# Will this change to a Trainium2 kernel pass its check?

The kernel runs 3 model parts in a row (falcon3, mt5d, qwen306) on the 8 cores of one Trainium2 chip. It is written with Tile and Bass and kept as a source tree under src/, which a build step joins into one file. The check builds it, runs it in the instruction-level simulator with the race detector on, and compares the outputs with a reference. The source before the change passes.

## The change

~~~diff
--- a/src/mt5d/cross.py
+++ b/src/mt5d/cross.py
@@ -13,7 +13,7 @@
     at, tokens = part(i)
     bank = k.bank[(0, 1, 2, 7)[i]][:, 0:24 * n * len(tiles)]
     x = p.x[:, at, tokens]
-    y0 = p.y0_all[:, core:core + n, :].rearrange("p r (i n) -> p i r n", i=6)[:, at]
+    y0 = p.h_all[:, core:core + n, :].rearrange("p r (i n) -> p i r n", i=6)[:, at]
     k.V.wait(full)
     x_in = k.V.up(k.dve.tensor_tensor(x.rearrange("p i (r n) -> p i r n", n=24), bank.rearrange("p (i r n) -> p i r n", r=n, n=24), y0, ALU.add))
     k.A.wait(x_in)
--- a/src/mt5d/ffn.py
+++ b/src/mt5d/ffn.py
@@ -1,8 +1,8 @@
 from src.common import norms
-from src.common.kernel import ACT, ALU
+from src.common.kernel import ACT, ALU, ds
 from src.common.tokens import pairs
-from src.mt5d import out
-from src.mt5d.config import DIM, HALVES
+from src.mt5d import out, qkv
+from src.mt5d.config import DIM, OWN
 def gain(k, n):
     return k.c.col("mt5d_g_m").unsqueeze(3).to_broadcast([128, 3, 2, n])
 def first(k, behind):
@@ -39,52 +39,42 @@
                              skip_group_check=True)
     k.V.wait(k.P.up(mm))
     return k.V.up(k.dve.scalar_tensor_tensor(p.next[:], p.l_x[:], c.core[:], o[:, 0:96].rearrange("p (i n) -> p i n", i=6), ALU.mult, ALU.add))
-def stream(k, banks, column, row):
-    p, c, sq = k.m, k.c, []
-    for u, bank in enumerate(banks):
-        b, at = k.bank[bank], slice(2 * u, 2 * u + 2)
-        k.V.wait(k.P.up(out.product(k, out.side_by_side(b, 192, 2 * u), p.wco, p.mix_all[1], (2 * u, 2 * u + 1), 0, 192)))
-        x_in = k.V.up(k.dve.tensor_tensor(p.x[:, at, :], b[:, 0:384].rearrange("p (i n) -> p i n", i=2), p.x[:, at, :], ALU.add))
-        k.A.wait(x_in)
-        for m in range(2):
-            h_in = k.act.activation(p.h[:, 2 * u + m, :], p.x[:, 2 * u + m, :], ACT.Copy, scale=c.col("mt5d_g_m")[:, u, m:m + 1])
-        p.h_in = k.A.up(h_in)
-        k.G.wait(x_in)
-        sq.append(k.G.up(k.pool.tensor_tensor(p.sq[:, at, :], p.x[:, at, :], p.x[:, at, :], ALU.mult)))
-    col, row = k.bank[column], k.bank[row]
-    k.P.wait(*sq)
-    for t, (lo, n) in enumerate(HALVES):
-        for j in range(6):
-            mm = k.pe.matmul(col[0:n, t:t + 1], p.sq[:, j, lo:lo + n], c.ones[:, 0:1], start=t == 0 and j == 0, stop=j == 5, skip_group_check=True)
-    full = k.P.up(mm)
-    r = [p.small[0:n, 17 + t:18 + t] for t, (_, n) in enumerate(HALVES)]
-    ready = [norms.power(k, r[t], col[0:n, t:t + 1], DIM, full)[1] for t, (_, n) in enumerate(HALVES)]
-    for t, (lo, n) in enumerate(HALVES):
-        k.V.wait(ready[t])
-        diag = k.V.up(k.dve.tensor_scalar(p.diag[0:n, t, 0:n], c.ident_f[0:n, 0:n], r[t], None, ALU.mult))
-    k.P.wait(diag)
-    for t, (lo, n) in enumerate(HALVES):
-        mm = k.pe.matmul(row[:, lo:lo + n], c.ones_f[0:n, :], p.diag[0:n, t, 0:n], start=True, stop=True, skip_group_check=True)
-    k.A.wait(k.P.up(mm))
-    p.r_in = k.A.up(k.act.copy(p.inv[:], row[:, 0:192]))
+def own_tokens(k):
+    p, at = k.m, ds(k.rank * OWN, OWN)
+    k.pool.tensor_copy(p.o_mix[:], p.mix_all[1][:, 0:6, at])
+    k.G.up(k.pool.tensor_copy(p.o_x[:], p.x[:, :, at]))
+def own(k, banks):
+    p, c = k.m, k.c
+    a, col, row = (k.bank[i] for i in banks)
+    split = "p (r m) n -> p r m n"
+    k.V.wait(k.P.up(out.product(k, out.side_by_side(a, OWN), p.wco, p.o_mix, range(6), 0, OWN)))
+    x_in = k.V.up(k.dve.tensor_tensor(p.o_x[:], a[:, 0:144].rearrange("p (i n) -> p i n", i=6), p.o_x[:], ALU.add))
+    k.A.wait(x_in)
+    sq = k.A.up(k.act.activation(p.o_sq[:], p.o_x[:], ACT.Square))
+    k.V.wait(x_in)
+    k.V.up(k.dve.tensor_tensor(p.o_g[:].rearrange(split, m=2), p.o_x[:].rearrange(split, m=2), gain(k, OWN), ALU.mult))
+    k.P.wait(sq)
+    for i in range(6):
+        mm = k.pe.matmul(col[0:OWN, 0:1], p.o_sq[:, i, :], c.ones[:, 0:1], start=i == 0, stop=i == 5)
+    r = p.small[0:OWN, 16:17]
+    _, ready = norms.power(k, r, col[0:OWN, 0:1], DIM, k.P.up(mm))
+    k.V.wait(ready)
+    k.P.wait(k.V.up(k.dve.tensor_scalar(p.diag[:], c.ident_f[0:OWN, 0:OWN], r, None, ALU.mult)))
+    k.V.wait(k.P.up(k.pe.matmul(row[:, 0:OWN], c.ones_f[0:OWN, :], p.diag[:], start=True, stop=True)))
+    k.V.up(k.dve.tensor_tensor(p.o_h[:], p.o_g[:], row[:, 0:OWN].unsqueeze(1).to_broadcast([128, 6, OWN]), ALU.mult))
 def products(k, m):
-    p, b = k.m, k.bank[m]
-    k.P.wait(p.h_in)
+    p = k.m
     for i, w in enumerate((p.gate, p.up)):
-        for j in range(6):
-            mm = k.pe.matmul(b[:, 192 * i:192 * i + 192], w[:, j, 128 * m:128 * m + 128], p.h[:, j, :], start=i == 0 and j == 0, stop=j == 5,
-                             skip_group_check=True)
-    return k.P.up(mm)
+        full = qkv.product(k, w[:, :, 128 * m:128 * m + 128], k.bank[m], 192 * i)
+    return full
 def rest(k, full, banks):
     p, acts = k.m, []
-    wide = p.inv[:].unsqueeze(1).to_broadcast([128, 2, 192])
     for m in range(2):
-        k.V.wait(full[m], p.r_in)
-        k.A.wait(k.V.up(k.dve.tensor_tensor(p.g[m][:], k.bank[m][:, 0:384].rearrange("p (i n) -> p i n", i=2), wide, ALU.mult)))
-        acts.append(k.A.up(k.act.activation(p.act[m][:], p.g[m][:, 0, :], ACT.Gelu_apprx_tanh)))
+        k.A.wait(full[m])
+        acts.append(k.A.up(k.act.activation(p.act[m][:], k.bank[m][:, 0:192], ACT.Gelu_apprx_tanh)))
     for m in range(2):
         k.V.wait(acts[m])
-        hid = k.V.up(k.dve.tensor_tensor(p.hid[:, m, :], p.act[m][:], p.g[m][:, 1, :], ALU.mult))
+        hid = k.V.up(k.dve.tensor_tensor(p.hid[:, m, :], p.act[m][:], k.bank[m][:, 192:384], ALU.mult))
     k.P.wait(hid)
     for u, bank in enumerate(banks):
         b = k.bank[bank]
@@ -92,12 +82,12 @@
             for j in range(2):
                 mm = k.pe.matmul(b[:, 192 * (i % 2):192 * (i % 2) + 192], p.down[:, j, pairs(i)], p.hid[:, j, :],
                                  start=i % 2 == 0 and j == 0, stop=j == 1, skip_group_check=True)
-        k.V.wait(k.P.up(mm))
+        full = k.P.up(mm)
+        line, copy = (k.V, k.dve.tensor_copy) if u == 1 else (k.A, k.act.copy)
+        line.wait(full)
         for i in range(2):
-            x = p.x[:, 2 * u + i, :].rearrange("p (s n) -> p s n", s=8)
-            src = b[:, 192 * i:192 * i + 192].rearrange("p (s n) -> p s n", s=8)
-            part = k.dve.scalar_tensor_tensor(p.part[:, :, 2 * u + i, :], x, k.c.core[:], src, ALU.mult, ALU.add)
-        k.V.up(part)
+            part = copy(p.part[:, :, 2 * u + i, :], b[:, 192 * i:192 * i + 192].rearrange("p (s n) -> p s n", s=8))
+        line.up(part)
 def send_next(k):
     k.x.gather(k.m.next_in[:], k.m.next[:].rearrange("p i n -> p (i n)"), "R p f -> S p R f")
 def send(k):
--- a/src/mt5d/plan.py
+++ b/src/mt5d/plan.py
@@ -3,15 +3,15 @@
 class Plan:
     def __init__(self, a):
         self.w_in = {}
-        C = a.region("C", 16)
-        self.mem = C.take("m_mem", [128, 5, 768], BF16, (F_FRONT, F_WO2))
-        self.memT = C.take("m_memT", [128, 6, 640], BF16, (F_FRONT, F_WO2))
+        A = a.region("A", 24, 15)
+        self.mem = A.take("m_mem", [128, 5, 768], BF16, (F_FFN, M_QKV))
+        self.memT = A.take("m_memT", [128, 6, 640], BF16, (F_DOWN, M_QKV))
         A = a.region("A", 0, 24)
         self.wo = A.take("m_wo", [128, 6, 768], BF16, (F_FFN, M_CROSS))
         self.wco = A.take("m_wco", [128, 6, 768], BF16, (M_QKV, M_FFN))
-        self.x = A.take("m_x", [128, 6, 192], F32, (M_MID, Q_FFN))
+        self.x = A.take("m_x", [128, 6, 192], F32, (M_MID, M_FFN))
         self.sq = a.region("A", 45.75).take("m_sq", [128, 6, 192], BF16, (M_MID, M_FFN))
-        self.h = a.region("E", 8).take("m_h", [128, 6, 192], BF16, (M_MID, Q_FFN))
+        self.h = a.region("E", 8).take("m_h", [128, 6, 192], BF16, (M_MID, M_CROSS))
         D = a.region("D")
         for n in ("wck", "wcv", "wq", "wk", "wv", "wcq"):
             setattr(self, n, D.take("m_" + n, [128, 6, 128], BF16, (F_FRONT, M_CROSS)))
@@ -21,7 +21,7 @@
         self.gate = B.take("m_gate", [128, 6, 256], BF16, (F_FFN2, Q_FFN))
         self.up = B.take("m_up", [128, 6, 256], BF16, (F_FFN2, Q_FFN))
         self.down = B.take("m_down", [128, 2, 768], BF16, (F_FFN2, Q_FFN))
-        self.y0_all = B.take("m_y0_all", [128, 8, 144], BF16, (M_QKV, M_CROSS))
+        self.h_all = B.take("m_h_all", [128, 8, 144], BF16, (M_QKV, Q_FFN))
         self.r_all = B.take("m_r_all", [128, 8, 24], F32, (M_QKV, M_FFN))
         self.mix_all = [t.take(f"m_mix_all{i}", [128, 8, 192], BF16, (M_SELF, M_FFN)) for i, t in enumerate((B, D))]
         self.part_in = B.take("m_part_in", [128, 8, 144], BF16, (M_FFN, Q_OUT))
@@ -34,8 +34,11 @@
         self.l_r, self.l_g = (B.take("m_l_" + n, [128, w], F32, (M_FFN, M_FFN)) for n, w in (("r", 16), ("g", 64)))
         self.l_act = B.take("m_l_act", [128, 32], F32, (M_FFN, M_FFN))
         self.l_hid = B.take("m_l_hid", [128, 2, 16], BF16, (M_FFN, M_FFN))
-        self.g = [B.take(f"m_g{i}", [128, 2, 192], F32, (M_FFN, Q_FFN)) for i in range(2)]
         self.act = [B.take(f"m_act{i}", [128, 192], F32, (M_FFN, Q_FFN)) for i in range(2)]
+        self.o_mix = B.take("m_o_mix", [128, 6, 24], BF16, (M_FFN, M_FFN))
+        self.o_x, self.o_g = (B.take("m_o_" + n, [128, 6, 24], F32, (M_CROSS, Q_OUT)) for n in "xg")
+        self.o_sq, self.o_h = (B.take("m_o_" + n, [128, 6, 24], BF16, (M_FFN, Q_FFN)) for n in ("sq", "h"))
+        self.diag = B.take("m_diag", [24, 24], F32, (M_FFN, Q_FFN))
         S = a.region("S", 4, 4)
         live = (F_DOWN2, Q_FFN)
         self.y0 = S.take("m_y0", [128, 6, 24], BF16, live)
@@ -55,7 +58,6 @@
         self.cp = [S.take(f"m_cp{g}", [128, 640], BF16, (M_CROSS, M_CROSS)) for g in range(3)]
         self.cpT = [S.take(f"m_cpT{g}", [128, 5, 128], BF16, (M_CROSS, M_CROSS)) for g in range(3)]
         S = a.region("S", 16, 5)
-        self.diag = S.take("m_diag", [128, 2, 128], F32, (M_FFN, M_OUT))
         self.y1T = S.take("m_y1T", [128, 6, 24], BF16, (M_OUT, Q_OUT))
         self.y1r = S.take("m_y1r", [24, 768], BF16, (M_OUT, Q_OUT))
 
--- a/src/mt5d/qkv.py
+++ b/src/mt5d/qkv.py
@@ -7,14 +7,14 @@
         split = w[:].rearrange("p (r m) n -> p r m n", m=2)
         k.V.wait(*p.w_in[n])
         p.w_in[n] = [k.V.up(k.dve.tensor_tensor(split, split, k.c.col(gain).unsqueeze(3).to_broadcast([128, 3, 2, 128]), ALU.mult))]
-def send(k):
-    k.x.gather(k.m.y0_all[:], k.m.y0[:].rearrange("p i n -> p (i n)"), "R p f -> S p R f")
+def send(k, own):
+    k.x.gather(k.m.h_all[:], own[:].rearrange("p i n -> p (i n)"), "R p f -> S p R f")
 def send_factors(k):
     k.x.gather(k.m.r_all[:], k.m.r[:], "R p f -> S p R f")
 def product(k, w, b, at=0):
     p = k.m
     for j in range(6):
-        mm = k.pe.matmul(b[:, at:at + 192].rearrange("p (r n) -> p r n", r=8), w[:, j, :], p.y0_all[:, :, 24 * j:24 * j + 24],
+        mm = k.pe.matmul(b[:, at:at + 192].rearrange("p (r n) -> p r n", r=8), w[:, j, :], p.h_all[:, :, 24 * j:24 * j + 24],
                          start=at == 0 and j == 0, stop=j == 5, skip_group_check=True)
     return k.P.up(mm)
 def factored(k, out, b, n, full):
--- a/src/mt5d/reduce.py
+++ b/src/mt5d/reduce.py
@@ -1,10 +1,11 @@
 from src.common.arena import BF16
+from src.common.kernel import ALU
 from src.common.products import added
 def run(k, banks):
     p, c = k.m, k.c
     b = k.bank[banks[0]]
     k.V.wait(added(k, b[:, 0:144], lambda s: p.part_in[:, s, :]))
-    total = k.V.up(k.dve.tensor_copy(p.y1T[:], b[:, 0:144].rearrange("p (i n) -> p i n", i=6)))
+    total = k.V.up(k.dve.tensor_tensor(p.y1T[:], b[:, 0:144].rearrange("p (i n) -> p i n", i=6), p.o_x[:], ALU.add))
     b = k.bank[banks[1]].bitcast(BF16)
     k.P.wait(total)
     for i in range(6):
--- a/src/schedule.py
+++ b/src/schedule.py
@@ -27,7 +27,7 @@
         k.sp_rank = k.sp.partition_id()
         k.head = k.sp_rank % m_config.ACTIVE
         load.wo(k)
-        m_load.source(k)
+        load.gate_up(k, 0, "gate")
         k.c.make_rest(k)
         front.run(k)
     attention.send(k, 0)
@@ -37,21 +37,18 @@
     with Section(k):
         k.c.turn_cols(k, k.bank[6])
         front.own_x(k)
-        memory.turn(k, range(5), (0, 4, 7, 2, 5))
+        warm(k, 4, 11)
     for t in range(2):
         with Section(k):
             if t == 0:
                 k.w.hold_sent(p.mix[1])
-                load.gate_up(k, 0, "gate")
                 load.gate_up(k, 0, "up", 0, 1)
             wo.run(k, t)
         wo.send(k, t)
     with Section(k):
         wo.squares(k)
         wo.residual(k)
-        memory.keys(k, (4, 7))
-        memory.values(k, 3, 0, 4, k.A, k.act.copy)
-        memory.values(k, 6, 4, 5, k.V, k.dve.tensor_copy)
+        warm(k, 4, 14)
     wo.send_squares(k)
     wo.send_residual(k)
     with Section(k):
@@ -68,8 +65,8 @@
         down.first(k)
         down.product(k, (4, 5))
         m_load.heads(k)
+        m_load.source(k)
         load.down(k, 1, 4)
-        m_load.plain(k, "wo", "w_o")
     down.send(k)
 def mt5d(k):
     p = k.m
@@ -77,22 +74,25 @@
         qkv.gained(k, ("wq", "wk", "wv"), "mt5d_g_a")
         qkv.gained(k, ("wcq",), "mt5d_g_c")
         down.others(k, 6)
-        down.product(k, (6,))
+        memory.turn(k, (0, 1, 2), (4, 5, 7))
     with Section(k):
         tables(k, LN_EXP)
         p.norm.square(p.y0[:], reduce.add_up(k, 0, 4))
-        down.product(k, (8,), by_dve=True)
-    qkv.send(k)
+        memory.turn(k, (3, 4), (6, 7))
+    qkv.send(k, p.y0)
     with Section(k):
         k.w.hold(p.norm.factors(k.bank[5]))
-        q_load.keys(k, 0, 8)
-        down.product(k, (9,))
+        m_load.plain(k, "wo", "w_o")
+        q_load.keys(k, 0, 4)
+        memory.keys(k, (4, 0))
     qkv.send_factors(k)
     with Section(k):
-        down.product(k, (7, 10))
+        memory.values(k, 6, 0, 4, k.A, k.act.copy)
+        memory.values(k, 2, 4, 5, k.V, k.dve.tensor_copy)
     with Section(k):
         m_attention.run(k)
         k.w.hold(p.mix_in)
+        q_load.keys(k, 4, 8)
         m_load.plain(k, "wco", "w_co")
         m_load.paired(k, "gate", "w_gate")
         m_load.paired(k, "up", "w_up")
@@ -100,8 +100,8 @@
         load.down(k, 2, 4)
     m_attention.send(k, 0)
     with Section(k):
-        k.turner.run(k, 10, (0, 1, 2, 5))
-        down.product(k, (11,))
+        k.turner.run(k, 6, (0, 1, 2))
+        down.product(k, (7, 11), by_dve=True)
         reduce.copy(k)
         q_attention.zeros(k)
         q_qkv.gains(k)
@@ -112,27 +112,32 @@
         q_load.front(k, "kv")
         q_load.values(k, 0, 2)
     m_attention.send(k, 1)
-    down.send_rest(k, 0, 192)
     with Section(k):
-        k.turner.run(k, 6, (4, 5, 6))
-        down.product(k, (12, 13))
+        k.turner.run(k, 7, (4, 5, 6))
+        down.product(k, (6, 8))
     with Section(k):
         k.w.hold(m_ffn.first(k, lambda: tables(k, GELU)))
         q_load.values(k, 2, 8)
     m_ffn.send_next(k)
     with Section(k):
-        m_ffn.stream(k, (4, 5, 6), 0, 3)
+        m_ffn.own_tokens(k)
+        m_ffn.own(k, (4, 5, 6))
         tables(k, LN_EXP)
+    qkv.send(k, p.o_h)
+    with Section(k):
+        down.product(k, (9, 10))
+        k.turner.run(k, 3, (4, 5, 6))
 def qwen306(k):
     p = k.q
     with Section(k):
         q_load.rest(k)
         q_qkv.take_x(k, 4)
+        tiles = [(14, down.fill(k, 14))]
+        q_qkv.run(k, 4, 5, 6, 7)
         units = [m_ffn.products(k, 0)]
-        q_qkv.run(k, 4, 5, 6, 7)
+        q_attention.scores(k, 4, 5, 6)
         units.append(m_ffn.products(k, 1))
-        q_attention.scores(k, 4, 5, 6)
-        tiles = [(i, down.fill(k, i)) for i in (14, 15)]
+        tiles.append((15, down.fill(k, 15)))
         q_attention.turned(k, 4, 5, 6)
         q_attention.mixed(k, 4)
         q_ffn.parts(k, p.wo, p.mix, 2, 7, p.part[0], p.mix_in, p.w_in["wo"])
@@ -144,9 +149,10 @@
         m_ffn.rest(k, units, (4, 5, 6))
         for i, full in tiles:
             down.move(k, i, k.bank[i % 4], full)
+        down.product(k, (12, 13))
         tables(k, LN_EXP)
     m_ffn.send(k)
-    down.send_rest(k, 192, 368)
+    down.send_rest(k, 0, 368)
     with Section(k):
         p.x_in = q_ffn.total(k, p.sum1, 5, p.x, p.x0)
         p.norm.begin(p.x[:], "qwen306_g_m", p.x_in, p.h)
@@ -180,7 +186,7 @@
     m.norm = Columns(k, m_config.TILES, m_config.OWN, m_config.DIM, m.ysq, m.r)
     q.norm = Columns(k, q_config.TILES, q_config.SEQ, q_config.DIM, q.sq, q.r)
     k.turner = cache.Turner(k)
-    into = (*f.mix_all, *f.x1_all, f.ssq_all, f.x1_own, *f.part_in, m.y0_all, m.r_all, *m.mix_all, m.part_in, m.next_in, q.sum1, q.sum2)
+    into = (*f.mix_all, *f.x1_all, f.ssq_all, f.x1_own, *f.part_in, m.h_all, m.r_all, *m.mix_all, m.part_in, m.next_in, q.sum1, q.sum2)
     k.x = Exchange(k, 21, [t[:] for t in into] + [t[:, :] for t in (k.y0_all, k.y1_all)])
     with tc.manual_schedule():
         falcon3(k)
~~~

## Review

The change moves m_mem and m_memT to region A, uses m_h_all for two gathers and reorders schedule.py. Hazards to settle: region A overlap, m_h_all reuse, bank order, lost waits. In what order do the falcon3 sections run before the change, from the first load on?

~~~text
$ cat -n src/schedule.py | sed -n '1,80p'
1	from src.common.consts import Consts
2	from src.common.exchange import Exchange
3	from src.common.kernel import Kernel
4	from src.common.lines import Section
5	from src.common.norms import Columns
6	from src.common.warm import warm
7	from src.falcon3 import attention, down, ffn, front, load, plan, reduce, wo
8	from src.mt5d import attention as m_attention, config as m_config, cross, ffn as m_ffn, load as m_load, memory, plan as m_plan, qkv, reduce as m_reduce
9	from src.qwen306 import attention as q_attention, cache, config as q_config, ffn as q_ffn, load as q_load, plan as q_plan, qkv as q_qkv
10	LN_EXP, SILU, GELU = "natural_log_exp_and_others", "silu_and_others", "gelu_apprx_tanh_and_others"
11	def tables(k, name):
12	    k.act.preload_act_table_set(name)
13	def falcon3(k):
14	    p = k.f
15	    with Section(k):
16	        tables(k, LN_EXP)
17	        k.w.depth = 6
18	        load.x(k)
19	        k.c.make(k)
20	        load.gain(k)
21	        load.turn_rows(k)
22	        k.c.load(k)
23	        k.rank = k.pool.partition_id()
24	        load.own_x(k)
25	        k.c.load_core(k)
26	        load.qkv(k)
27	        k.sp_rank = k.sp.partition_id()
28	        k.head = k.sp_rank % m_config.ACTIVE
29	        load.wo(k)
30	        m_load.source(k)
31	        k.c.make_rest(k)
32	        front.run(k)
33	    attention.send(k, 0)
34	    with Section(k):
35	        attention.second(k)
36	    attention.send(k, 1)
37	    with Section(k):
38	        k.c.turn_cols(k, k.bank[6])
39	        front.own_x(k)
40	        memory.turn(k, range(5), (0, 4, 7, 2, 5))
41	    for t in range(2):
42	        with Section(k):
43	            if t == 0:
44	                k.w.hold_sent(p.mix[1])
45	                load.gate_up(k, 0, "gate")
46	                load.gate_up(k, 0, "up", 0, 1)
47	            wo.run(k, t)
48	        wo.send(k, t)
49	    with Section(k):
50	        wo.squares(k)
51	        wo.residual(k)
52	        memory.keys(k, (4, 7))
53	        memory.values(k, 3, 0, 4, k.A, k.act.copy)
54	        memory.values(k, 6, 4, 5, k.V, k.dve.tensor_copy)
55	    wo.send_squares(k)
56	    wo.send_residual(k)
57	    with Section(k):
58	        k.w.hold_sent(p.x1g[1])
59	        k.w.depth = 4
60	        load.gate_up(k, 0, "up", 1, 2)
61	        load.gate_up(k, 1)
62	        ffn.start(k)
63	        for group in (2, 3):
64	            load.gate_up(k, group)
65	        load.down(k, 0, 4)
66	        k.w.depth = 6
67	        ffn.finish(k, lambda: tables(k, SILU))
68	        down.first(k)
69	        down.product(k, (4, 5))
70	        m_load.heads(k)
71	        load.down(k, 1, 4)
72	        m_load.plain(k, "wo", "w_o")
73	    down.send(k)
74	def mt5d(k):
75	    p = k.m
76	    with Section(k):
77	        qkv.gained(k, ("wq", "wk", "wv"), "mt5d_g_a")
78	        qkv.gained(k, ("wcq",), "mt5d_g_c")
79	        down.others(k, 6)
80	        down.product(k, (6,))
~~~

schedule.py lines 11 to 80 gave the falcon3 order. The stage names used in spans and the order of tiles in region A, B0, B1 and S matter now. Where does src/mt5d/plan.py place each tile before the change?

~~~text
$ cat -n src/mt5d/plan.py | sed -n '1,60p'
1	from src.common.arena import BF16, F32
2	from src.common.stages import F_DOWN, F_DOWN2, F_FFN, F_FFN2, F_FRONT, F_WO2, M_CO, M_CROSS, M_FFN, M_MID, M_OUT, M_QKV, M_SELF, Q_ATT, Q_FFN, Q_OUT, Q_QKV
3	class Plan:
4	    def __init__(self, a):
5	        self.w_in = {}
6	        C = a.region("C", 16)
7	        self.mem = C.take("m_mem", [128, 5, 768], BF16, (F_FRONT, F_WO2))
8	        self.memT = C.take("m_memT", [128, 6, 640], BF16, (F_FRONT, F_WO2))
9	        A = a.region("A", 0, 24)
10	        self.wo = A.take("m_wo", [128, 6, 768], BF16, (F_FFN, M_CROSS))
11	        self.wco = A.take("m_wco", [128, 6, 768], BF16, (M_QKV, M_FFN))
12	        self.x = A.take("m_x", [128, 6, 192], F32, (M_MID, Q_FFN))
13	        self.sq = a.region("A", 45.75).take("m_sq", [128, 6, 192], BF16, (M_MID, M_FFN))
14	        self.h = a.region("E", 8).take("m_h", [128, 6, 192], BF16, (M_MID, Q_FFN))
15	        D = a.region("D")
16	        for n in ("wck", "wcv", "wq", "wk", "wv", "wcq"):
17	            setattr(self, n, D.take("m_" + n, [128, 6, 128], BF16, (F_FRONT, M_CROSS)))
18	        self.ck = D.take("m_ck", [128, 640], BF16, (F_FRONT, M_CROSS))
19	        self.cv = D.take("m_cv", [128, 5, 128], BF16, (F_FRONT, M_CROSS))
20	        B = a.region("B0")
21	        self.gate = B.take("m_gate", [128, 6, 256], BF16, (F_FFN2, Q_FFN))
22	        self.up = B.take("m_up", [128, 6, 256], BF16, (F_FFN2, Q_FFN))
23	        self.down = B.take("m_down", [128, 2, 768], BF16, (F_FFN2, Q_FFN))
24	        self.y0_all = B.take("m_y0_all", [128, 8, 144], BF16, (M_QKV, M_CROSS))
25	        self.r_all = B.take("m_r_all", [128, 8, 24], F32, (M_QKV, M_FFN))
26	        self.mix_all = [t.take(f"m_mix_all{i}", [128, 8, 192], BF16, (M_SELF, M_FFN)) for i, t in enumerate((B, D))]
27	        self.part_in = B.take("m_part_in", [128, 8, 144], BF16, (M_FFN, Q_OUT))
28	        self.next_in = B.take("m_next_in", [128, 8, 96], BF16, (M_FFN, Q_QKV))
29	        self.part = B.take("m_part", [128, 8, 6, 24], BF16, (M_SELF, Q_OUT))
30	        self.next = B.take("m_next", [128, 6, 16], BF16, (M_FFN, Q_ATT))
31	        self.hid = B.take("m_hid", [128, 2, 192], BF16, (M_FFN, Q_FFN))
32	        self.l_x = B.take("m_l_x", [128, 6, 16], F32, (M_FFN, M_FFN))
33	        self.l_sq, self.l_h = (B.take("m_l_" + n, [128, 6, 16], BF16, (M_FFN, M_FFN)) for n in ("sq", "h"))
34	        self.l_r, self.l_g = (B.take("m_l_" + n, [128, w], F32, (M_FFN, M_FFN)) for n, w in (("r", 16), ("g", 64)))
35	        self.l_act = B.take("m_l_act", [128, 32], F32, (M_FFN, M_FFN))
36	        self.l_hid = B.take("m_l_hid", [128, 2, 16], BF16, (M_FFN, M_FFN))
37	        self.g = [B.take(f"m_g{i}", [128, 2, 192], F32, (M_FFN, Q_FFN)) for i in range(2)]
38	        self.act = [B.take(f"m_act{i}", [128, 192], F32, (M_FFN, Q_FFN)) for i in range(2)]
39	        S = a.region("S", 4, 4)
40	        live = (F_DOWN2, Q_FFN)
41	        self.y0 = S.take("m_y0", [128, 6, 24], BF16, live)
42	        self.ysq = S.take("m_ysq", [128, 6, 24], BF16, live)
43	        self.r = S.take("m_r", [128, 24], F32, live)
44	        self.small = S.take("m_small", [128, 24], F32, live)
45	        self.qk = S.take("m_qk", [128, 2, 192], BF16, live)
46	        self.mix = S.take("m_mix", [128, 192], BF16, live)
47	        self.inv = S.take("m_inv", [128, 192], F32, live)
48	        self.memT_in, self.cv_in = [], []
49	        S = a.region("S", 13, 8)
50	        self.vT = S.take("m_vT", [128, 192], BF16, (M_QKV, M_SELF))
51	        self.v = S.take("m_v", [128, 2, 128], BF16, (M_QKV, M_SELF))
52	        self.p = [S.take(f"m_p{g}", [128, n], BF16, (M_SELF, M_SELF)) for g, n in enumerate((128, 128, 192))]
53	        self.pT = [S.take(f"m_pT{g}", [128, n, 128], BF16, (M_SELF, M_SELF)) for g, n in enumerate((1, 1, 2))]
54	        S = a.region("S", 13, 8)
55	        self.cp = [S.take(f"m_cp{g}", [128, 640], BF16, (M_CROSS, M_CROSS)) for g in range(3)]
56	        self.cpT = [S.take(f"m_cpT{g}", [128, 5, 128], BF16, (M_CROSS, M_CROSS)) for g in range(3)]
57	        S = a.region("S", 16, 5)
58	        self.diag = S.take("m_diag", [128, 2, 128], F32, (M_FFN, M_OUT))
59	        self.y1T = S.take("m_y1T", [128, 6, 24], BF16, (M_OUT, Q_OUT))
60	        self.y1r = S.take("m_y1r", [24, 768], BF16, (M_OUT, Q_OUT))
~~~

The tiles of falcon3 that share region A and B must be known to judge the moved m_mem and m_memT. Where does src/falcon3/plan.py place them and with what spans?

~~~text
$ cat -n src/falcon3/plan.py | sed -n '1,58p'
1	from src.common.arena import BF16, F32
2	from src.falcon3.config import DOWN
3	from src.common.stages import F_ATT, F_DOWN, F_FFN, F_FFN2, F_FRONT, F_WO, F_WO2, M_CO, M_FFN, M_MID, M_OUT, M_QKV, M_SELF, Q_FFN, Q_OUT
4	EARLY = (F_FRONT, F_FRONT)
5	class Plan:
6	    def __init__(self, a):
7	        self.ffn_in = {}
8	        A = a.region("A")
9	        self.x_rows = A.take("f_x_rows", [128, 2, 2048], BF16, EARLY)
10	        self.xT = A.take("f_xT", [128, 16, 256], BF16, EARLY)
11	        self.wq, self.wk, self.wv = (A.take(f"f_w{n}", [128, 16, 256], BF16, EARLY) for n in "qkv")
12	        self.wo = A.take("f_wo", [128, 16, 256], BF16, (F_FRONT, F_WO2))
13	        B = a.region("B0"), a.region("B1")
14	        self.gate, self.up = ([r.take(f"f_{n}{g}", [128, 4, 1024], BF16, (F_FRONT, F_FFN)) for g in range(4)] for r, n in zip(B, ("gate", "up")))
15	        C = a.region("C")
16	        self.down_in = [[], [], []]
17	        self.down = [C.take(f"f_down{i}", [128, 8, 128 * (DOWN[i + 1] - DOWN[i])], BF16, (F_FFN, M_CO)) for i in range(3)]
18	        self.x_gained = a.region("C").take("f_x_gained", [128, 2, 256], F32, (F_FRONT, F_WO2))
19	        E = a.region("E")
20	        self.mix_all = [E.take(f"f_mix_all{t}", [128, 8, 256], BF16, (F_ATT, F_WO2)) for t in range(2)]
21	        self.x1_all = [E.take(f"f_x1_all{t}", [128, 8, 256], BF16, (F_WO, F_FFN2)) for t in range(2)]
22	        self.x1_own = E.take("f_x1_own", [128, 8, 64], BF16, (F_WO2, Q_FFN))
23	        self.ssq_all = E.take("f_ssq_all", [8, 256], F32, (F_WO, F_FFN))
24	        self.part_in = [a.region(r, at).take(f"f_part_in{i}", [128, 8, n], BF16, live) for i, (r, at, n, live) in enumerate((
25	            ("E", 0, 144, (F_DOWN, M_QKV)), ("A", 40, 368, (M_CO, Q_FFN))))]
26	        self.part = [a.region("E", 8 + 2.25 * i).take(f"f_part{i}", [128, 8, n], BF16, (F_DOWN, last)) for i, (n, last) in enumerate((
27	            (144, M_SELF), (368, Q_FFN)))]
28	        self.junk = a.region("E", 8).take("f_junk", [128, 2048], BF16, EARLY)
29	        S = a.region("S", 0, 8)
30	        self.q, self.k, self.v = (S.take(f"f_{n}", [128, 2, 256], BF16, (F_FRONT, F_ATT)) for n in "qkv")
31	        self.mix = [S.take(f"f_mix{t}", [128, 256], BF16, (F_ATT, F_WO2)) for t in range(2)]
32	        self.x_ownT = S.take("f_x_ownT", [128, 2, 256], BF16, (F_FRONT, F_WO2))
33	        self.rbc = S.take("f_rbc", [128, 256], F32, (F_FRONT, F_FFN2))
34	        self.small = S.take("f_small", [128, 16], F32, (F_FRONT, F_FFN))
35	        F = a.region("S", 8, 9)
36	        self.t1, self.t2 = (F.take(f"f_t{i}", [128, 2, 256], F32, EARLY) for i in (1, 2))
37	        self.tables = F.take("f_tables", [128, 2, 256], F32, EARLY)
38	        self.cos_rows, self.sin_rows = (F.take(f"f_{n}_rows", [128, 2, 128], BF16, EARLY) for n in ("cos", "sin"))
39	        self.diag = F.take("f_diag", [128, 2, 128], F32, EARLY)
40	        self.gain, self.gain_raw = F.take("f_gain", [128, 16], F32, EARLY), F.take("f_gain_raw", [128, 16], BF16, EARLY)
41	        W = a.region("S", 8, 8)
42	        self.x1f = [W.take(f"f_x1f{t}", [128, 2, 128], F32, (F_WO, F_FFN)) for t in range(2)]
43	        self.x1g = [W.take(f"f_x1g{t}", [128, 256], BF16, (F_WO, F_FFN)) for t in range(2)]
44	        self.sq = [W.take(f"f_sq{t}", [128, 256], BF16, (F_WO, F_WO2)) for t in range(2)]
45	        self.x1b = W.take("f_x1b", [128, 8, 64], BF16, (F_WO, F_FFN))
46	        self.ssq = W.take("f_ssq", [1, 256], F32, (F_WO, F_FFN))
47	        self.diag2 = W.take("f_diag2", [128, 2, 128], F32, (F_WO, F_FFN))
48	        T = a.region("S", 17, 4)
49	        self.p = [T.take(f"f_p{t}", [128, 256], BF16, (F_ATT, F_ATT)) for t in range(2)]
50	        self.pT = [T.take(f"f_pT{t}", [128, 2, 128], BF16, (F_ATT, F_ATT)) for t in range(2)]
51	        self.plain = a.region("S", 20).take("f_plain", [128, 2, 256], BF16, EARLY)
52	        self.x_own = a.region("S", 19).take("f_x_own", [128, 2, 256], BF16, (F_FRONT, F_ATT))
53	        self.hid = a.region("S", 0).take("f_hid", [128, 8, 256], BF16, (F_FFN, M_CO))
54	        self.act = [a.region("S", 4 + 3 * t).take(f"f_act{t}", [128, 256], F32, (F_FFN, F_FFN2)) for t in range(2)]
55	        self.glu = [a.region("S", 16 + 2 * t).take(f"f_glu{t}", [128, 2, 256], F32, (F_FFN, F_FFN2)) for t in range(2)]
56	        Y = a.region("S", 8, 5)
57	        self.y0T = Y.take("f_y0T", [128, 16, 32], BF16, (F_DOWN, Q_OUT))
58	        self.y0r = Y.take("f_y0r", [32, 2048], BF16, (M_OUT, Q_OUT))
~~~

falcon3 wq, wk and wv lie on A 16 to 40 KiB with span F_FRONT, so m_mem at A 24 lies on their bytes, but its span starts at F_FFN. Section decides what orders one section against the next. What does src/common/lines.py do at the start and end of a Section?

~~~text
$ cat -n src/common/lines.py | sed -n '1,74p'
1	class Counter:
2	    def __init__(self, k, name):
3	        self.k, self.sem, self.n, self.base, self.clocks = k, k.tc.alloc_semaphore(name), 0, 0, {}
4	        k.counters.append(self)
5	    def up(self, ins, by=1, line=None):
6	        ins.then_inc(self.sem, by)
7	        self.n += by
8	        self.clocks[self.n] = dict(line.seen)
9	        return self, self.n
10	def implies(mark, other):
11	    (who, n), (c, m) = mark, other
12	    return n >= m if who is c else who.clocks[n].get(c, 0) >= m
13	class Line(Counter):
14	    def __init__(self, k, eng, name):
15	        super().__init__(k, name)
16	        self.eng, self.seen, self.name, self.open = eng, {}, name, set()
17	    def up(self, ins):
18	        mark = super().up(ins, 1, self)
19	        for touched in self.open:
20	            self.k.section.touch(mark, *touched)
21	        self.open = set()
22	        return mark
23	    def wait(self, *marks):
24	        for m in marks:
25	            if m is None:
26	                continue
27	            who, n = m
28	            if n > who.base and n > self.seen.get(who, 0):
29	                self.eng.wait_ge(who.sem, n - who.base)
30	                for c, v in (*who.clocks[n].items(), (who, n)):
31	                    self.seen[c] = max(v, self.seen.get(c, 0))
32	class Engine:
33	    def __init__(self, line):
34	        self.line = line
35	    def __getattr__(self, name):
36	        method, line = getattr(self.line.eng, name), self.line
37	        def call(*args, **kw):
38	            named = (("out" if i == 0 else "", a) for i, a in enumerate(args))
39	            for key, a in (*named, *kw.items()):
40	                if hasattr(a, "tensor"):
41	                    line.open.add((a.tensor.name, key in ("out", "accum_out")))
42	            return method(*args, **kw)
43	        return call
44	class Section:
45	    def __init__(self, k):
46	        self.k, self.done, self.last = k, {}, {}
47	    def __enter__(self):
48	        for c in self.k.counters:
49	            c.base = c.n
50	        self.body = self.k.tc.tile_critical(done=self.done)
51	        self.body.__enter__()
52	        self.k.section = self
53	        return self
54	    def touch(self, mark, name, writes):
55	        who, n = mark
56	        self.last.setdefault((name, writes), {})[who] = n
57	    def marks(self, name):
58	        found = dict(self.last.get((name, True), {}))
59	        if not (found and name in self.k.arena.constants):
60	            for who, n in self.last.get((name, False), {}).items():
61	                found[who] = max(n, found.get(who, 0))
62	        found = list(found.items())
63	        return [m for m in found if not any(implies(o, m) for o in found if o is not m)]
64	    def __exit__(self, *exc):
65	        if exc[0] is None:
66	            for c in self.k.counters:
67	                if c.n > c.base:
68	                    self.done[c.sem, c.n - c.base] = []
69	                assert not getattr(c, "open", None), f"{c.name}: no mark behind the uses of {c.open}"
70	            for name in dict.fromkeys(name for name, _ in self.last):
71	                for who, n in self.marks(name):
72	                    self.done.setdefault((who.sem, n - who.base), []).append(self.k.arena.tensors[name][:])
73	        self.k.section = None
74	        return self.body.__exit__(*exc)
~~~

qkv.send now serves two gathers into m_h_all, so the exchange has to be read. How does src/common/exchange.py keep count, slots and receive buffers of a gather?

~~~text
$ cat -n src/common/exchange.py | sed -n '1,42p'
1	from concourse import mybir
2	from concourse.libnrt import ArmIdentity, get_dma_mask_from_physical
3	ARMS = 128
4	def core_of(arm, rank):
5	    first = int(arm) - int(arm) % 8
6	    chip = [ArmIdentity(first + q, n=ARMS) for q in range(8)]
7	    return next(a.pa for a in chip if a.logical % 8 == rank)
8	def route(arm, source, target):
9	    return get_dma_mask_from_physical(core_of(arm, source).phys, core_of(arm, target).phys)
10	class Exchange:
11	    def __init__(self, k, sems, shared):
12	        self.tc = k.tc
13	        self.block = k.tc.collective(replica_groups=[list(range(8))], sems=sems, shared_outs=shared)
14	        self.cc = self.block.__enter__()
15	        self.free = list(self.cc.sems)
16	    def send(self, dst, src, late, **pattern):
17	        sem = self.free.pop(0)
18	        arrival = sem, self.cc.remote_dma_broadcast_einops(dst, src, remote_sem=sem, **pattern), dst
19	        if late:
20	            return arrival
21	        self.arrive(arrival)
22	    def arrive(self, arrival, block=False):
23	        sem, inc, dst = arrival
24	        self.cc.wait_inc(sem, inc, acquire=[dst], block_collective=block)
25	    def gather(self, dst, src, pattern, late=False):
26	        return self.send(dst, src, late, repeat=pattern)
27	    def scatter(self, dst, src, pattern):
28	        self.send(dst, src, False, rearrange=pattern)
29	    def to_first(self, dst, slot, src):
30	        sem = self.free.pop(0)
31	        for arm in self.tc.SwitchCoreId([mybir.EngineType.Pool], n=ARMS):
32	            rank, target = arm.logical % 8, core_of(arm, 0)
33	            self.cc.remote_dma(slot(rank), src, remote_sem=sem, pid=target.pnc, routing_id=target.rid,
34	                               dma_engine_mask=route(arm, rank, 0))
35	        return sem, dst
36	    def first_has(self, *arrivals):
37	        for arm in self.tc.SwitchCoreId([mybir.EngineType.Pool], n=ARMS):
38	            if arm.logical % 8 == 0:
39	                for sem, dst in arrivals:
40	                    self.cc.wait_inc(sem, sum(route(arm, r, 0).bit_count() for r in range(8)), acquire=[dst])
41	    def close(self):
42	        self.block.__exit__(None, None, None)
~~~

The new own function replaces stream and reads banks, gain and small tiles. What do the unchanged first lines of src/mt5d/ffn.py do with banks, p.small and x?

~~~text
$ cat -n src/mt5d/ffn.py | sed -n '1,80p'
1	from src.common import norms
2	from src.common.kernel import ACT, ALU
3	from src.common.tokens import pairs
4	from src.mt5d import out
5	from src.mt5d.config import DIM, HALVES
6	def gain(k, n):
7	    return k.c.col("mt5d_g_m").unsqueeze(3).to_broadcast([128, 3, 2, n])
8	def first(k, behind):
9	    p, c = k.m, k.c
10	    b, u, o = k.bank[1], k.bank[2], k.bank[7]
11	    split = "p (r m) n -> p r m n"
12	    k.P.wait(*p.w_in["wco"])
13	    full = k.P.up(out.product(k, out.side_by_side(b, 16), p.wco, p.mix_all[1], range(6), 0, 16))
14	    k.V.wait(full)
15	    x_in = k.V.up(k.dve.tensor_tensor(p.l_x[:], b[:, 0:96].rearrange("p (i n) -> p i n", i=6), p.x[:, :, 0:16], ALU.add))
16	    k.A.wait(x_in)
17	    sq = k.A.up(k.act.activation(p.l_sq[:], p.l_x[:], ACT.Square))
18	    k.V.wait(x_in)
19	    h = k.V.up(k.dve.tensor_tensor(p.l_h[:].rearrange(split, m=2), p.l_x[:].rearrange(split, m=2), gain(k, 16), ALU.mult))
20	    k.P.wait(sq)
21	    for i in range(6):
22	        mm = k.pe.matmul(k.bank[0][:, 0:16], c.ones[:], p.l_sq[:, i, :], start=i == 0, stop=i == 5)
23	    ready = norms.rsqrt(k, p.l_r[:], k.bank[0][:, 0:16], DIM, k.P.up(mm))
24	    behind()
25	    k.P.wait(h, *p.w_in["gate"], *p.w_in["up"])
26	    for n, w in enumerate(t[:, :, 128 * m:128 * m + 128] for t in (p.gate, p.up) for m in range(2)):
27	        for j in range(6):
28	            mm = k.pe.matmul(u[:, 16 * n:16 * n + 16], w[:, j, :], p.l_h[:, j, :], start=n == 0 and j == 0, stop=j == 5, skip_group_check=True)
29	    k.V.wait(k.P.up(mm), ready)
30	    four = "p (i n) -> p i n"
31	    r = p.l_r[:].unsqueeze(1).to_broadcast([128, 4, 16])
32	    k.A.wait(k.V.up(k.dve.tensor_tensor(p.l_g[:].rearrange(four, i=4), u[:, 0:64].rearrange(four, i=4), r, ALU.mult)))
33	    k.V.wait(k.A.up(k.act.activation(p.l_act[:], p.l_g[:, 0:32], ACT.Gelu_apprx_tanh)))
34	    hid = k.V.up(k.dve.tensor_tensor(p.l_hid[:].rearrange("p m n -> p (m n)"), p.l_act[:], p.l_g[:, 32:64], ALU.mult))
35	    k.P.wait(hid, *p.w_in["down"])
36	    for j in range(2):
37	        for i in range(6):
38	            mm = k.pe.matmul(o[:, 16 * i:16 * i + 16], p.down[:, j, pairs(i)], p.l_hid[:, j, :], start=i == 0 and j == 0, stop=j == 1,
39	                             skip_group_check=True)
40	    k.V.wait(k.P.up(mm))
41	    return k.V.up(k.dve.scalar_tensor_tensor(p.next[:], p.l_x[:], c.core[:], o[:, 0:96].rearrange("p (i n) -> p i n", i=6), ALU.mult, ALU.add))
42	def stream(k, banks, column, row):
43	    p, c, sq = k.m, k.c, []
44	    for u, bank in enumerate(banks):
45	        b, at = k.bank[bank], slice(2 * u, 2 * u + 2)
46	        k.V.wait(k.P.up(out.product(k, out.side_by_side(b, 192, 2 * u), p.wco, p.mix_all[1], (2 * u, 2 * u + 1), 0, 192)))
47	        x_in = k.V.up(k.dve.tensor_tensor(p.x[:, at, :], b[:, 0:384].rearrange("p (i n) -> p i n", i=2), p.x[:, at, :], ALU.add))
48	        k.A.wait(x_in)
49	        for m in range(2):
50	            h_in = k.act.activation(p.h[:, 2 * u + m, :], p.x[:, 2 * u + m, :], ACT.Copy, scale=c.col("mt5d_g_m")[:, u, m:m + 1])
51	        p.h_in = k.A.up(h_in)
52	        k.G.wait(x_in)
53	        sq.append(k.G.up(k.pool.tensor_tensor(p.sq[:, at, :], p.x[:, at, :], p.x[:, at, :], ALU.mult)))
54	    col, row = k.bank[column], k.bank[row]
55	    k.P.wait(*sq)
56	    for t, (lo, n) in enumerate(HALVES):
57	        for j in range(6):
58	            mm = k.pe.matmul(col[0:n, t:t + 1], p.sq[:, j, lo:lo + n], c.ones[:, 0:1], start=t == 0 and j == 0, stop=j == 5, skip_group_check=True)
59	    full = k.P.up(mm)
60	    r = [p.small[0:n, 17 + t:18 + t] for t, (_, n) in enumerate(HALVES)]
61	    ready = [norms.power(k, r[t], col[0:n, t:t + 1], DIM, full)[1] for t, (_, n) in enumerate(HALVES)]
62	    for t, (lo, n) in enumerate(HALVES):
63	        k.V.wait(ready[t])
64	        diag = k.V.up(k.dve.tensor_scalar(p.diag[0:n, t, 0:n], c.ident_f[0:n, 0:n], r[t], None, ALU.mult))
65	    k.P.wait(diag)
66	    for t, (lo, n) in enumerate(HALVES):
67	        mm = k.pe.matmul(row[:, lo:lo + n], c.ones_f[0:n, :], p.diag[0:n, t, 0:n], start=True, stop=True, skip_group_check=True)
68	    k.A.wait(k.P.up(mm))
69	    p.r_in = k.A.up(k.act.copy(p.inv[:], row[:, 0:192]))
70	def products(k, m):
71	    p, b = k.m, k.bank[m]
72	    k.P.wait(p.h_in)
73	    for i, w in enumerate((p.gate, p.up)):
74	        for j in range(6):
75	            mm = k.pe.matmul(b[:, 192 * i:192 * i + 192], w[:, j, 128 * m:128 * m + 128], p.h[:, j, :], start=i == 0 and j == 0, stop=j == 5,
76	                             skip_group_check=True)
77	    return k.P.up(mm)
78	def rest(k, full, banks):
79	    p, acts = k.m, []
80	    wide = p.inv[:].unsqueeze(1).to_broadcast([128, 2, 192])
~~~

Open hazard: own_tokens writes m_o_mix and m_o_x on Pool, and the own lines in the change show no wait on that mark before out.product reads m_o_mix. Which body does out.product have?

~~~text
$ grep -rnE . src/mt5d/out.py
1:from src.common.tokens import pairs
2:def product(k, out, w, mix, tiles, lo, n, first=True):
3:    for i in tiles:
4:        for c in range(6):
5:            mm = k.pe.matmul(out(i), w[:, c, pairs(i)], mix[:, c, lo:lo + n], start=first and i == tiles[0] and c == 0, stop=c == 5,
6:                             skip_group_check=True)
7:    return mm
8:def side_by_side(bank, n, first=0):
9:    return lambda i: bank[:, n * (i - first):n * (i - first) + n]
~~~

out.product holds no wait. Whether Tile orders accesses inside a tile_critical section is open. Which docs pages speak of tile_critical, race detection or unwritten reads?

~~~text
$ grep -rnE 'tile_critical|race detect|RaceDetect|uninit|unwritten|never written' docs
(library or docs, not printed)
~~~

The docs grep pointed to 02-tile.md lines 118 to 140 on critical sections. What does Tile wait for at the start of a section with done marks, and does it add any wait inside?

~~~text
$ cat -n docs/trainium-docs/programming-models/02-tile.md | sed -n '114,166p'
(library or docs, not printed)
~~~

By 02-tile.md line 118 Tile puts no waits between the instructions of a section's body; by line 153, with done=, Tile does hold an instruction of the body back until what came earlier on the tensors it accesses is over. The change to the own section must be compared with every other place where a Pool mark is set. Which lines of src set or wait on a G mark or use k.pool, and does any wait by P or V cover own_tokens?

~~~text
$ grep -rnE 'k\.G|k\.pool|k\.rank|OWN' src
src/schedule.py:23:        k.rank = k.pool.partition_id()
src/schedule.py:180:    m.norm = Columns(k, m_config.TILES, m_config.OWN, m_config.DIM, m.ysq, m.r)
src/qwen306/attention.py:7:    k.pool.memset(p.qrow[:], 0.0)
src/qwen306/attention.py:8:    k.pool.memset(p.sum2[:], 0.0)
src/qwen306/attention.py:9:    p.zeroed = k.G.up(k.pool.memset(p.qpad[:], 0.0))
src/qwen306/qkv.py:15:        last = k.pool.tensor_scalar(p.gain[:, cols], c.ones_f[:, cols], c.head(0, j), None, ALU.mult)
src/qwen306/qkv.py:16:    k.G.wait(k.G.up(last))
src/qwen306/qkv.py:17:    p.gains_in = k.G.up(k.pool.tensor_scalar(p.gain_cos[:], p.gain[:], c.head(1, 0), None, ALU.mult))
src/common/stages.py:1:F_FRONT, F_ATT, F_WO, F_WO2, F_FFN, F_FFN2, F_DOWN, F_DOWN2 = range(8)
src/common/consts.py:53:        b.load(self.core, self.core[:], self.table[ds(k.rank, 1), :, :].rearrange("c p n -> (c p) n"))
src/common/consts.py:56:        line, g, v = k.G, k.pool, k.dve
src/common/consts.py:69:                k.G.wait(self.iotas)
src/common/norms.py:10:    k.G.wait(read)
src/common/norms.py:11:    return read, k.G.up(k.pool.tensor_tensor(out, out, k.c.power[0:out.shape[0], 0:out.shape[1]], ALU.pow))
src/mt5d/config.py:3:OWN = 24
src/mt5d/plan.py:2:from src.common.stages import F_DOWN, F_DOWN2, F_FFN, F_FFN2, F_FRONT, F_WO2, M_CO, M_CROSS, M_FFN, M_MID, M_OUT, M_QKV, M_SELF, Q_ATT, Q_FFN, Q_OUT, Q_QKV
src/mt5d/plan.py:40:        live = (F_DOWN2, Q_FFN)
src/mt5d/ffn.py:52:        k.G.wait(x_in)
src/mt5d/ffn.py:53:        sq.append(k.G.up(k.pool.tensor_tensor(p.sq[:, at, :], p.x[:, at, :], p.x[:, at, :], ALU.mult)))
src/falcon3/down.py:2:from src.falcon3.config import DOWN, MT5
src/falcon3/down.py:13:    part = next(g for g in range(3) if i < DOWN[g + 1])
src/falcon3/down.py:15:    return k.pe.matmul(k.bank[i % 4][:, 0:n], p.down[part][:, j, pairs(i - DOWN[part])], p.hid[:, j, 0:n], start=j == 0, stop=j == 7)
src/falcon3/reduce.py:15:    k.G.up(k.pool.tensor_copy(k.f.y0T[:, 0:MT5, 0:24], k.m.y0[:]))
src/falcon3/config.py:6:DOWN = (0, 6, 12, 16)
src/falcon3/front.py:109:    p.k_in = [turn(k, 5, p.k, kk, p.tables, tables, t, line, eng) for t, (line, eng) in enumerate(((k.V, k.dve), (k.G, k.pool)))]
src/falcon3/plan.py:2:from src.falcon3.config import DOWN
src/falcon3/plan.py:3:from src.common.stages import F_ATT, F_DOWN, F_FFN, F_FFN2, F_FRONT, F_WO, F_WO2, M_CO, M_FFN, M_MID, M_OUT, M_QKV, M_SELF, Q_FFN, Q_OUT
src/falcon3/plan.py:17:        self.down = [C.take(f"f_down{i}", [128, 8, 128 * (DOWN[i + 1] - DOWN[i])], BF16, (F_FFN, M_CO)) for i in range(3)]
src/falcon3/plan.py:25:            ("E", 0, 144, (F_DOWN, M_QKV)), ("A", 40, 368, (M_CO, Q_FFN))))]
src/falcon3/plan.py:26:        self.part = [a.region("E", 8 + 2.25 * i).take(f"f_part{i}", [128, 8, n], BF16, (F_DOWN, last)) for i, (n, last) in enumerate((
src/falcon3/plan.py:57:        self.y0T = Y.take("f_y0T", [128, 16, 32], BF16, (F_DOWN, Q_OUT))
src/falcon3/load.py:2:from src.falcon3.config import DOWN
src/falcon3/load.py:9:    k.batch[2].load(k.f.x_own, k.f.x_own[:], src[:, :, ds(k.rank * 256, 256)])
src/falcon3/load.py:45:    lo, hi = DOWN[part:part + 2]
src/falcon3/wo.py:34:    k.G.wait(p.x1_in)
src/falcon3/wo.py:38:            last = k.pool.tensor_copy(dst[:, m, s:s + n // w, at:at + w], src)
src/falcon3/wo.py:39:    k.G.up(last)
~~~

Pool's write and PE's read of m_o_mix stay unordered in the own section. What does the library say about the uninitialized-read check, in particular for bytes that another tensor wrote earlier, and about precedence over a race?

~~~text
$ grep -rnE 'uninitialized_read|[Uu]ninitialized (read|SBUF|PSUM|memory)|another tensor'"'"'s|race.* first|other tensor (wrote|owns)|last written (by|through)' lib/concourse
(library or docs, not printed)
~~~

bass_interp_rust.pyi lines 461 to 465 describe a check, on by default, under which reading unwritten bytes, or bytes that another tensor wrote last, raises. Since PE may reach m_o_mix before Pool, which engine issues remote_dma_broadcast_einops, and so stands ahead of own_tokens?

~~~text
$ grep -rnE 'def (remote_dma_broadcast_einops|wait_inc|remote_dma_broadcast|remote_dma)\b|Pool('"'"'s)? (queue|waits|issues|sends)|GpSimd (sends|issues|waits)|on (GpSimd|Pool)\b|EngineType.Pool' lib/concourse/tile.py
(library or docs, not printed)
~~~

tile.py line 605 puts a collective's transfers on Pool's queue. So own_tokens likely follows the send of m_next on Pool, while PE has no such wait before own. The open point for the run is whether the simulator raises on the read of m_o_mix by PE or on the race behind it.

## Verdict

1. The change replaces stream by own_tokens and own in one Section. own_tokens copies m_mix_all1 and m_x into m_o_mix and m_o_x on Pool, and its mark is not returned.
2. Before, ffn.py line 46 read m_mix_all1 itself, an earlier gather's tile, which exchange.py line 24 names in acquire=.
3. Now out.product reads m_o_mix on PE. out.py lines 2 to 7 hold no wait; own waits for no G mark before it. By 02-tile.md line 118 Tile puts none between the body's instructions, so this hazard likely fires; the DVE add on m_o_x has the same gap.
4. Order: the transfer of m_next stands ahead on Pool and needs ffn.py line 41 on DVE, behind the last matmul of first. PE goes straight on, so likely reads first. m_o_mix then holds bytes of other tiles (f_gate in B0), and the read check of bass_interp_rust.pyi line 461 raises. A race report instead stays possible.
5. Closed: m_mem and m_memT take A 24 to 39 KiB, falcon3 wk and wv there end in F_FRONT, before F_FFN.
6. Open, weighed less: the second gather into m_h_all against other cores' cross reads (cross.py unread), which comes after the own section.

Forecast: bad read.

## The check

~~~text
tile_stack_falcon3_mt5d_qwen306.py: 41 modules, 1855 lines
E   concourse.bass_interp.WorkerFailure: Worker process crashed during simulation: 1 (exit code 1), 2 (exit code 1), 3 (exit code 1), 4 (exit code 1), 5 (exit code 1), 6 (exit code 1), 7 (exit code 1), 8 (exit code 1)
E   Worker 1 raised RuntimeError: Attempt to read data for sbuf tensor timed_kernel/m_o_mix_211 (id: 124) accessed memory that's potentially conflicting with
E     - timed_kernel/f_gate3_117 (debug: Some(OpDebugInfo(OpDebugInfoData { op_name: None, tensorizer_id: None, filename: Some("tile_stack_falcon3_mt5d_qwen306.py"), lineno: Some(29), bass_funcname: Some("common_arena__Arena.place"), kernel_name: Some("test_tile_stack_falcon3_mt5d_qwen306:timed_kernel"), 
E    [len(self.mem_ids) = 193]
E   caused by RuntimeError: in instruction I-2581: OpDebugInfo(OpDebugInfoData { op_name: None, tensorizer_id: None, filename: Some("tile_stack_falcon3_mt5d_qwen306.py"), lineno: Some(88), bass_funcname: Some("common_lines__Engine.__getattr__.<locals>.call"), kernel_name: Some("test_tile_stack_falcon3_mt5d_qwen306:timed_kernel"), 
E   (The other workers' errors are in this exception's `raised`, and on stderr.)
1 failed
~~~

## Finding the cause

The check names m_o_mix read over bytes of f_gate3, which is the unordered Pool copy; it ends the run before the second gather. That gather into m_h_all must not meet cross reads on another core. What do lines 80 to 104 of src/mt5d/cross.py make the last mix depend on?

~~~text
$ cat -n src/mt5d/cross.py | sed -n '80,104p'
80	    q_in = k.A.up(k.act.activation(p.qk[:, 0, 0:128], k.bank[6][:, 0:128], ACT.Copy, scale=SCALE))
81	    factor = norms.rsqrt(k, p.small[:, R:R + 1], k.bank[5][:, 0:1], DIM, sums(k, 0, k.bank[5], sq))
82	    x_in, h_in = stream(k, 3, full)
83	    late = squares(k, 3, x_in)
84	    k.P.wait(q_in)
85	    ready = [maxima(k, 0, scores(k, 0), factor)]
86	    second = scores(k, 1)
87	    k.P.wait(h_in)
88	    q_in = k.P.up(q(k, 1, k.bank[7], range(6)))
89	    k.V.wait(q_in)
90	    q_in = k.V.up(k.dve.tensor_scalar(p.qk[:, 0, 128:192], k.bank[7][:, 0:64], SCALE, None, ALU.mult))
91	    ready.append(maxima(k, 1, second, factor))
92	    read, factor = norms.power(k, p.small[:, R + 1:R + 2], k.bank[5][:, 0:1], DIM, sums(k, 1, k.bank[5], [late, factor]))
93	    k.P.wait(q_in, read)
94	    ready.append(maxima(k, 2, scores(k, 2), factor))
95	    done = [exps(k, g, ready[g]) for g in range(3)]
96	    turn = lambda g: attention.turned(k, p.cp[g], p.cpT[g], [(g, 0, k.V, k.dve.tensor_copy)] + [(3 + g, 2, k.A, k.act.copy)] * (g == 2), done[g])
97	    weigh = lambda g: attention.weighed(k, g, p.cv, p.cpT[g], 640, turns[g])
98	    turns = [turn(0), turn(1)]
99	    k.P.wait(*p.cv_in)
100	    marks = [weigh(0)]
101	    turns.append(turn(2))
102	    marks += [weigh(1), weigh(2)]
103	    for t in range(2):
104	        attention.divided(k, t, *marks[t + 1])
~~~

src/ now holds the changed kernel. Which lines of src name own_tokens or m_ffn.first?

~~~text
$ grep -rnE 'own_tokens|m_ffn\.first|m_ffn\.own|send_next|q_load\.values\(k, 2, 8\)' src
src/schedule.py:119:        k.w.hold(m_ffn.first(k, lambda: tables(k, GELU)))
src/schedule.py:120:        q_load.values(k, 2, 8)
src/schedule.py:121:    m_ffn.send_next(k)
src/schedule.py:123:        m_ffn.own_tokens(k)
src/schedule.py:124:        m_ffn.own(k, (4, 5, 6))
src/mt5d/ffn.py:42:def own_tokens(k):
src/mt5d/ffn.py:91:def send_next(k):
~~~

The message gives instruction I-2581 and tensor m_o_mix for worker 1. Which engine and opcode does check.log give for I-2581, and does it name any other tensor or error?

~~~text
$ grep -rnE 'I-2581|conflicting|raised RuntimeError|RaceCondition' check.log
18:RuntimeError: in instruction I-2581: OpDebugInfo(OpDebugInfoData { op_name: None, tensorizer_id: None, filename: Some("tile_stack_falcon3_mt5d_qwen306.py"), lineno: Some(88), bass_funcname: Some("common_lines__Engine.__getattr__.<locals>.call"), kernel_name: Some("test_tile_stack_f
34:RuntimeError: Attempt to read data for sbuf tensor timed_kernel/m_o_mix_211 (id: 124) accessed memory that's potentially conflicting with
38:RuntimeError: in instruction I-2581: OpDebugInfo(OpDebugInfoData { op_name: None, tensorizer_id: None, filename: Some("tile_stack_falcon3_mt5d_qwen306.py"), lineno: Some(88), bass_funcname: Some("common_lines__Engine.__getattr__.<locals>.call"), kernel_name: Some("test_tile_stack_f
54:RuntimeError: Attempt to read data for sbuf tensor timed_kernel/m_o_mix_211 (id: 124) accessed memory that's potentially conflicting with
58:RuntimeError: in instruction I-2581: OpDebugInfo(OpDebugInfoData { op_name: None, tensorizer_id: None, filename: Some("tile_stack_falcon3_mt5d_qwen306.py"), lineno: Some(88), bass_funcname: Some("common_lines__Engine.__getattr__.<locals>.call"), kernel_name: Some("test_tile_stack_f
74:RuntimeError: Attempt to read data for sbuf tensor timed_kernel/m_o_mix_211 (id: 124) accessed memory that's potentially conflicting with
78:RuntimeError: in instruction I-2581: OpDebugInfo(OpDebugInfoData { op_name: None, tensorizer_id: None, filename: Some("tile_stack_falcon3_mt5d_qwen306.py"), lineno: Some(88), bass_funcname: Some("common_lines__Engine.__getattr__.<locals>.call"), kernel_name: Some("test_tile_stack_f
94:RuntimeError: Attempt to read data for sbuf tensor timed_kernel/m_o_mix_211 (id: 124) accessed memory that's potentially conflicting with
98:RuntimeError: in instruction I-2581: OpDebugInfo(OpDebugInfoData { op_name: None, tensorizer_id: None, filename: Some("tile_stack_falcon3_mt5d_qwen306.py"), lineno: Some(88), bass_funcname: Some("common_lines__Engine.__getattr__.<locals>.call"), kernel_name: Some("test_tile_stack_f
114:RuntimeError: Attempt to read data for sbuf tensor timed_kernel/m_o_mix_211 (id: 124) accessed memory that's potentially conflicting with
118:RuntimeError: in instruction I-2581: OpDebugInfo(OpDebugInfoData { op_name: None, tensorizer_id: None, filename: Some("tile_stack_falcon3_mt5d_qwen306.py"), lineno: Some(88), bass_funcname: Some("common_lines__Engine.__getattr__.<locals>.call"), kernel_name: Some("test_tile_stack_
134:RuntimeError: Attempt to read data for sbuf tensor timed_kernel/m_o_mix_211 (id: 124) accessed memory that's potentially conflicting with
[cut]
~~~

On the question about the gather: cross.py line 82 is the last stream, and its DVE sum stands ahead of the final mix that divided makes at line 104. check.log repeats m_o_mix at I-2581, and the printed lines name no engine. Does ordering the Pool copies by a section edge let the kernel pass?

The message names a read of m_o_mix that found bytes of f_gate3, so Pool's copy had not landed. In ffn.py own_tokens makes two Pool copies, into m_o_mix and m_o_x, and drops the mark of k.G.up. schedule.py lines 123 and 124 put own_tokens and own in one Section, where by 02-tile.md line 118 Tile puts no wait between the body's instructions; own starts with out.product on m_o_mix, and out.py has no wait either. On Pool the copies stand behind send_next at line 121, which needs m_next from DVE, so PE likely read first. The line that set it off is own_tokens inside the section of own. Moved to the section before, the copies precede own across an edge, and their Section lists both tiles in done= under the mark, for whose value, by 02-tile.md line 153, later dependent code on PE and DVE waits.

~~~diff
--- a/src/schedule.py
+++ b/src/schedule.py
@@ -116,11 +116,11 @@
         k.turner.run(k, 7, (4, 5, 6))
         down.product(k, (6, 8))
     with Section(k):
+        m_ffn.own_tokens(k)
         k.w.hold(m_ffn.first(k, lambda: tables(k, GELU)))
         q_load.values(k, 2, 8)
     m_ffn.send_next(k)
     with Section(k):
-        m_ffn.own_tokens(k)
         m_ffn.own(k, (4, 5, 6))
         tables(k, LN_EXP)
     qkv.send(k, p.o_h)
~~~

The kernel likely passes: m_o_mix and m_o_x are written on Pool in the section of m_ffn.first, and Section's done marks let Tile make PE and DVE of the own section wait for them. The copies likely overlap with first and no longer stand behind send_next.

~~~text
tile_stack_falcon3_mt5d_qwen306.py: 41 modules, 1855 lines
Relative error of output 0 in the simulator: 4.505e-03
Relative error of output 1 in the simulator: 7.323e-03
Relative error of output 2 in the simulator: 7.299e-03
1 passed
~~~

The fix was run again with one part left out at a time (lines of the changed kernel):
- src/schedule.py:119: needed; without it: E   concourse.bass_interp.WorkerFailure: Worker process crashed during simulation: 1 (exit code 1), 2 (exit code 1), 3 (exit code 1), 4 (exit code 1), 5 (exit code 1), 6 (exit code 1), 7 (exit code 1)
- src/schedule.py:123: needed; without it: E   concourse.bass_interp.WorkerRaceCondition: Worker process crashed during simulation: 1 (exit code 1), 2 (exit code 1), 3 (exit code 1), 4 (exit code 1), 5 (exit code 1), 6 (exit code 1), 7 (exit c

## Why

In src/mt5d/ffn.py, own_tokens copies into m_o_mix and m_o_x on Pool and drops the mark of k.G.up. The change put own_tokens and own in one Section of src/schedule.py, where out.product has PE read m_o_mix with no wait on that mark. The check stopped at a read of m_o_mix that found bytes of f_gate3. With own_tokens moved into the Section of m_ffn.first, the kernel passed. The runs isolate neither m_o_x, which DVE reads and which moved along, nor the copies' new place ahead of send_next.

To carry away: what failed here was a Pool write and its PE read in one Section without a wait on the write's mark, while stream's k.P.wait(*sq) before the change and the Section edge in the fix held.

Read before the verdict: src/schedule.py:1-80, src/mt5d/plan.py:1-60, src/falcon3/plan.py:1-58, src/common/lines.py:1-74, src/common/exchange.py:1-42, src/mt5d/ffn.py:1-80, docs/trainium-docs/programming-models/02-tile.md:114-166.
